# Will this change to a Trainium2 kernel pass its check?

The kernel runs 3 model parts in a row (qwen306, citri, f5) on the 8 cores of one Trainium2 chip. It is written with Tile and Bass and kept as a source tree under src/, which a build step joins into one file. The check builds it, runs it in the instruction-level simulator with the race detector on, and compares the outputs with a reference. The source before the change passes.

## The change

~~~diff
--- a/src/f5/attention.py
+++ b/src/f5/attention.py
@@ -65,21 +65,24 @@
     rope(0)
     rope(1)
     s.ends_at(bias(2, ready[2], 1.0), f["rsA"])
-    s.pe.need(biased[2])
-    turned = s.pe(turn_blocks(s, ar.bank16(5), [cols(f["qb"][:, 2, :], i) for i in range(QT)]))
-    s.act.need(turned)
-    v = s.act(nc.scalar.copy(f["V"][:].rearrange("p i n -> p (i n)"), ar.bank16(5)[:, 0:512]))
-    s.ends_at(v, f["qb"])
     s.ends_at(out[1], f["t1"], f["t2"], f["turn"], f["cosT"], f["sinT"])
     s.ends_at(biased[2], f["bias"], f["qn"])
-    return out[1], v
+    def values():
+        s.pe.need(biased[2])
+        turned = s.pe(turn_blocks(s, ar.bank16(5), [cols(f["qb"][:, 2, :], i) for i in range(QT)]))
+        s.act.need(turned)
+        v = s.act(nc.scalar.copy(f["V"][:].rearrange("p i n -> p (i n)"), ar.bank16(5)[:, 0:512]))
+        s.ends_at(v, f["qb"])
+        return v
+    return out[1], values
 def attention(k):
     nc, f = k.nc, k.f
     with Section(k, "f5_attention") as s:
-        ready = qkv(k, s)
+        rotated, values = qkv(k, s)
+        ready = [rotated]
         def scores(u, acc):
             i, h = u // 2, 64 * (u % 2)
-            s.pe.need(ready[u > 3])
+            s.pe.need(ready[-1])
             return nc.tensor.matmul(acc[:, 0:512], f["qkT"][h : h + 64, 0, 128 * i : 128 * i + 128], f["qkT"][h : h + 64, 1, :], start=True, stop=True)
         def collect(t, acc):
             for h in (0, 64):
@@ -88,8 +91,9 @@
             return m
         room = lambda u: (k.arena.bank(u % 4), (a.exp.get(u - 4),))
         a = Attention(k, s, [QT] * QT, f, 0, scores, collect, room, dve_brings=lambda t: t % 2 == 0, idle=WARM["step"], depth=3)
-        for _ in a.run():
-            pass
+        for u in a.run():
+            if u == 0:
+                ready.append(values())
         s.ends_at(a.score[7], f["qkT"])
         s.ends_at(a.out[3], f["mS"])
         s.sp.need(a.out[3])
~~~

## Review

The diff moves the value transpose and its copy into values(), called in the loop over a.run(), and it changes ready[u > 3] to ready[-1]. This look reads src/f5/attention.py from its first line to line 80: which banks, tiles and waits surround the moved instructions, and what do rsA, qb, bias and qn still have as readers?

~~~text
$ cat -n src/f5/attention.py | sed -n '1,80p'
1	from concourse import mybir
2	from src.common.attend import Attention
3	from src.common.mm import blocks, chain, cols, turn_blocks
4	from src.common.norm import spread_rstd
5	from src.common.order import Section
6	from src.common.warm import warm
7	from src.f5.setup import scale_weights
8	from src.f5.config import EPS, KT, QT, SCALE, WARM, source
9	ALU, ACT = mybir.AluOpType, mybir.ActivationFunctionType
10	def centre(k):
11	    nc, f, ar = k.nc, k.f, k.arena
12	    with Section(k, "f5_centre") as s:
13	        for i in range(2):
14	            three = slice(3 * i, 3 * i + 3)
15	            m = s.dve(nc.vector.scalar_tensor_tensor(out=f[f"hS{i}"][:], in0=ar.bank(2)[:, 0:64].unsqueeze(1).to_broadcast([128, 3, 64]), scalar=-1.0, in1=k.t["y1T"][:, three, 0:64], op0=ALU.mult, op1=ALU.add))
16	            s.ends_at(m, f[f"hS{i}"])
17	        s.ends_at(m, ar.psum[1], k.t["y1T"])
18	def norm(k):
19	    nc, f, ar = k.nc, k.f, k.arena
20	    with Section(k, "f5_norm") as s:
21	        sq = [s.act(nc.scalar.activation(f["sq"][:, 3 * i : 3 * i + 3, :], f[f"hS{i}"][:], ACT.Square)) for i in range(2)]
22	        wide, m = spread_rstd(k, s, [f["sq"][:, i % 6, :] for i in range(KT)], [sq[i % 6 // 3] for i in range(KT)], 64, 1.0, EPS, 7, f["rs"], f["dg"], WARM["power"], 4)
23	        warm(k, s, WARM["norm"], 4)
24	        s.act.need(m)
25	        m = s.act(nc.scalar.copy(f["rsS"][:], wide))
26	        s.ends_at(m, f["rsS"], f["sq"], ar.psum[3], f["hS0"], f["hS1"])
27	        marks = [s.dve(nc.vector.tensor_scalar(out=f["xb"][:, i, :], in0=k.t["y1T"][:, source(i), 0:64], scalar1=f["mb"][:, i : i + 1], scalar2=None, op0=ALU.add)) for i in range(KT)]
28	        s.ends_at(marks[-1], f["xb"], f["mb"], k.t["y1T"])
29	        scale_weights(k, s)
30	def qkv(k, s):
31	    nc, f, c, ar = k.nc, k.f, k.consts, k.arena
32	    item, loaded = k.stream.use(s, "fqkv")
33	    warm(k, s, WARM["gather"], 5)
34	    s.pe.need(loaded)
35	    rstd = f["rsA"][:].rearrange("p r t -> p (r t)")
36	    biased, out = [], []
37	    def project(j, half):
38	        pairs = [(cols(blocks(item.t, KT)[:, 3 * half + kk, :], j), f[f"hA{half}"][:, :, kk, :]) for kk in range(3)]
39	        return chain(s, ar.bank(j), pairs, first=half == 0, more=half == 0)
40	    def bias(j, m, scale):
41	        s.dve.need(m)
42	        n = s.dve(nc.vector.tensor_tensor(out=f["qn"][:, j, :], in0=ar.bank(j), in1=rstd, op=ALU.mult))
43	        s.act.need(n)
44	        biased.append(s.act(nc.scalar.activation(f["qb"][:, j, :], f["qn"][:, j, :], ACT.Identity, bias=f["bias"][:, j : j + 1], scale=scale)))
45	        return n
46	    def rope(j):
47	        s.pe.need(biased[j])
48	        m = s.pe(nc.tensor.matmul(ar.bank(3 + j), f["turn"][:], f["qb"][:, j, :], start=True, stop=True))
49	        s.dve.need(biased[j])
50	        a = s.dve(nc.vector.tensor_tensor(out=f["t1"][:, j, :], in0=f["qb"][:, j, :], in1=f["cosT"][:], op=ALU.mult))
51	        s.dve.need(m)
52	        b = s.dve(nc.vector.tensor_tensor(out=f["t2"][:, j, :], in0=ar.bank(3 + j), in1=f["sinT"][:], op=ALU.mult))
53	        s.dve.need(a, b)
54	        out.append(s.dve(nc.vector.tensor_tensor(out=f["qkT"][:, j, :], in0=f["t1"][:, j, :], in1=f["t2"][:, j, :], op=ALU.add)))
55	    first = [project(j, 0) for j in range(3)][-1]
56	    s.ends_at(s.pe(first), f["hA0"])
57	    ready = [s.pe(project(j, 1)) for j in range(2)]
58	    s.sp.need(ready[0])
59	    k.stream.pump(s, "fdown1")
60	    ready.append(s.pe(project(2, 1)))
61	    k.stream.free(s, "fqkv", ready[2])
62	    s.ends_at(ready[2], f["hA1"])
63	    bias(0, ready[0], 1.0)
64	    bias(1, ready[1], SCALE)
65	    rope(0)
66	    rope(1)
67	    s.ends_at(bias(2, ready[2], 1.0), f["rsA"])
68	    s.pe.need(biased[2])
69	    turned = s.pe(turn_blocks(s, ar.bank16(5), [cols(f["qb"][:, 2, :], i) for i in range(QT)]))
70	    s.act.need(turned)
71	    v = s.act(nc.scalar.copy(f["V"][:].rearrange("p i n -> p (i n)"), ar.bank16(5)[:, 0:512]))
72	    s.ends_at(v, f["qb"])
73	    s.ends_at(out[1], f["t1"], f["t2"], f["turn"], f["cosT"], f["sinT"])
74	    s.ends_at(biased[2], f["bias"], f["qn"])
75	    return out[1], v
76	def attention(k):
77	    nc, f = k.nc, k.f
78	    with Section(k, "f5_attention") as s:
79	        ready = qkv(k, s)
80	        def scores(u, acc):
~~~

The printed lines show ar.bank16(5) as the target of the transposes at line 69, and source of the V copy at line 71. biased[2] reads qn and bias, turned reads qb, and v reads bank 5. The end of rsA stands at line 67, the ends of qn and bias at line 74. This look takes the rest of attention: which banks does room use?

~~~text
$ cat -n src/f5/attention.py | sed -n '80,130p'
80	        def scores(u, acc):
81	            i, h = u // 2, 64 * (u % 2)
82	            s.pe.need(ready[u > 3])
83	            return nc.tensor.matmul(acc[:, 0:512], f["qkT"][h : h + 64, 0, 128 * i : 128 * i + 128], f["qkT"][h : h + 64, 1, :], start=True, stop=True)
84	        def collect(t, acc):
85	            for h in (0, 64):
86	                dst = f["mS"][h : h + 64, 2 * t : 2 * t + 2, :].rearrange("p s t -> p (s t)")
87	                m = s.act(nc.scalar.copy(dst, acc[h : h + 64, 2 * h : 2 * h + 128]))
88	            return m
89	        room = lambda u: (k.arena.bank(u % 4), (a.exp.get(u - 4),))
90	        a = Attention(k, s, [QT] * QT, f, 0, scores, collect, room, dve_brings=lambda t: t % 2 == 0, idle=WARM["step"], depth=3)
91	        for _ in a.run():
92	            pass
93	        s.ends_at(a.score[7], f["qkT"])
94	        s.ends_at(a.out[3], f["mS"])
95	        s.sp.need(a.out[3])
96	        k.stream.pump(s, "fdown3")
~~~

The diff calls values() after the first item from a.run(), on the class imported from src.common.attend at line 2. This look opens src/common/attend.py: what has been issued when u == 0 is yielded, which banks does the class take for scores, sums, transposes and outputs, and which instruction reads V?

~~~text
$ cat -n src/common/attend.py | sed -n '1,80p'
1	from src.common.softmax import RowStats, exp_rows, normalize
2	from src.common.warm import warm
3	class Attention:
4	    def __init__(self, k, s, keys, tensors, stats, scores, collect, room=None, ahead=lambda u: True, dve_brings=lambda t: False, idle=0, depth=1):
5	        self.k, self.s, self.keys = k, s, keys
6	        self.prob = tensors["prob0"], tensors["prob1"]
7	        self.probT, self.v, self.stat = (tensors[n] for n in ("probT", "V", "stat"))
8	        self.emit, self.collect, self.room, self.ahead, self.dve_brings, self.idle = scores, collect, room or self.pairs, ahead, dve_brings, idle
9	        self.resumed, self.depth = False, depth
10	        self.rows = RowStats(self.stat[:, stats:], 2 * len(keys))
11	        self.score, self.exp, self.norm, self.turned, self.back, self.mixed, self.out, self.acc, self.chunks = ({} for _ in range(9))
12	    def p(self, u):
13	        return self.prob[u // 2 % 2][:, u % 2, 0 : 128 * self.keys[u // 2]]
14	    def pairs(self, u):
15	        return self.k.arena.psum[u % 2], (self.exp.get(u - 2),)
16	    def scores(self, u):
17	        self.acc[u], ready = self.room(u)
18	        self.s.pe.need(*ready)
19	        self.score[u] = self.s.pe(self.emit(u, self.acc[u]))
20	    def softmax(self, u):
21	        acc = self.acc[u][:, 0 : 128 * self.keys[u // 2]]
22	        self.exp[u] = exp_rows(self.k, self.s, self.rows, u, acc, self.p(u), self.score.get(u), self.turned.get(u // 2 - 2))
23	    def normalize(self, t):
24	        self.norm[t] = normalize(self.k, self.s, self.rows, 2 * t, [self.p(2 * t), self.p(2 * t + 1)], [self.exp.get(2 * t), self.exp.get(2 * t + 1)])
25	    def turn(self, t):
26	        s, chunks = self.s, []
27	        s.pe.need(self.norm.get(t))
28	        for b in range(0, self.keys[t], 4):
29	            bank = self.k.arena.bank16(4 + b // 4)
30	            s.pe.need(*(self.back[o][b // 4] for o in (t - 1, t - 2) if o in self.back and len(self.back[o]) > b // 4))
31	            for kt in range(b, min(b + 4, self.keys[t])):
32	                for h in range(2):
33	                    at = 256 * (kt - b) + 128 * h
34	                    m = self.k.nc.tensor.transpose(bank[:, at : at + 128], self.prob[t % 2][:, h, 128 * kt : 128 * kt + 128], self.k.consts.ident[:])
35	            chunks.append(s.pe(m))
36	        warm(self.k, s, self.idle, 7)
37	        self.turned[t], self.chunks[t] = chunks[-1], chunks
38	    def bring(self, t):
39	        nc, s, self.back[t] = self.k.nc, self.s, []
40	        for b in range(0, self.keys[t], 4):
41	            on_dve = b == 0 and (self.dve_brings(t) or t > len(self.keys) - 3)
42	            mover = s.dve if on_dve else s.act
43	            mover.need(self.chunks[t][b // 4] if t in self.chunks else None, self.mixed.get(t - 2))
44	            end = min(b + 4, self.keys[t])
45	            dst, src = self.probT[:, t % 2, 256 * b : 256 * end], self.k.arena.bank16(4 + b // 4)[:, 0 : 256 * (end - b)]
46	            self.back[t].append(mover(nc.vector.tensor_copy(dst, src) if on_dve else nc.scalar.copy(dst, src)))
47	    def values(self, t):
48	        s, acc = self.s, self.k.arena.bank(6)[:, 0:256]
49	        s.pe.need(self.out.get(t - 1))
50	        for kt in range(self.keys[t]):
51	            s.pe.need(self.back[t][kt // 4] if t in self.back else None)
52	            m = self.k.nc.tensor.matmul(acc, self.v[:, kt, :], self.probT[:, t % 2, 256 * kt : 256 * kt + 256], start=kt == 0, stop=kt == self.keys[t] - 1)
53	        self.mixed[t] = s.pe(m)
54	        warm(self.k, s, self.idle, 7)
55	        s.act.need(self.mixed[t])
56	        self.out[t] = self.collect(t, acc)
57	    def behind(self, t, h):
58	        if t > 0:
59	            self.turn(t - 1) if h else self.normalize(t - 1)
60	        if t > 1:
61	            self.values(t - 2) if h else self.bring(t - 2)
62	    def run(self):
63	        n = len(self.keys)
64	        for u in range(2 * n):
65	            for v in range(u, u + 1 + self.depth):
66	                if v < 2 * n and v not in self.acc and (v == u or self.ahead(v)):
67	                    self.scores(v)
68	            self.softmax(u)
69	            self.behind(u // 2, u % 2)
70	            yield u
71	        self.normalize(n - 1)
72	        self.bring(n - 2)
73	        self.turn(n - 1)
74	        self.bring(n - 1)
75	        self.values(n - 2)
76	        self.values(n - 1)
77	        last = n - 1
78	        self.lists(self.turned[last], *self.prob, self.k.consts.ident)
79	        self.lists(self.mixed[last], self.probT, self.v, self.k.arena.psum[2])
80	        self.lists(self.norm[last], self.stat)
~~~

The lines answer it: run emits scores 0 to 3 before yielding u == 0, since depth is 3, and room sends score 2 to bank 2. Line 42 has DVE read bank 2 into qn after out[1] was emitted, and the removed lead wait on biased[2] preceded scores. V is read in attend.py line 52. Hazards: bank 2 overwritten early, V read early, bank 5, qb's end, a blocked queue. How does src/common/arena.py place banks, and does it order their accesses?

~~~text
$ cat -n src/common/arena.py | sed -n '1,60p'
1	from concourse import mybir
2	BF16, F32 = mybir.dt.bfloat16, mybir.dt.float32
3	P = 128
4	RING = 126 * 1024
5	KEEP = RING
6	WORK = KEEP + 8192
7	TOTAL = 207 * 1024
8	class Arena:
9	    def __init__(self, nc, stack):
10	        self.nc = nc
11	        self.base = (nc.sbuf_base + 31) // 32 * 32
12	        stack.enter_context(nc.sbuf_tensor("arena", [P, TOTAL], mybir.dt.uint8))
13	        self.placed = {}
14	        self.warm = self.at("warm", [P, 512], BF16, KEEP + 4480)
15	        self.psum = [nc.alloc_psum_tensor(f"pair{i}", [P, 1024], F32) for i in range(4)]
16	    def at(self, name, shape, dtype, offset):
17	        size = 4 if dtype == F32 else 2
18	        for n in shape[1:]:
19	            size *= n
20	        assert offset + size <= TOTAL, (name, offset, size)
21	        t = self.nc.alloc_sbuf_tensor_at(name, list(shape), dtype, offset=self.base + offset)
22	        self.placed[name] = t
23	        return t
24	    def plan(self, table, prefix, base=WORK):
25	        return {n: self.at(f"{prefix}_{n}", shape, dtype, base + off) for n, (off, shape, dtype) in table.items()}
26	    def bank(self, i):
27	        return self.psum[i // 2][:, (i % 2) * 512 : (i % 2 + 1) * 512]
28	    def bank16(self, i):
29	        return self.bank(i).bitcast(BF16)
~~~

Section comes from src.common.order, imported at line 5 of src/f5/attention.py, and its need decides whether the score on PE waits for DVE. Which lines of src/common/order.py define need, the engine call and ends_at?

~~~text
$ grep -rnE 'class |def |add_|dep|wait' src/common/order.py
2:class Mark(NamedTuple):
5:class Lane:
6:    def __init__(self, engine, sem):
8:    def __call__(self, inst):
12:    def need(self, *marks):
15:                self.engine.wait_ge(m.lane.sem, m.n)
17:class Section:
18:    def __init__(self, kit, name):
26:    def __enter__(self):
30:    def dma(self, sem, out, in_, engine=None):
35:    def ends_at(self, mark, *tensors):
38:    def __exit__(self, *exc):
~~~

src/common/arena.py lines 26 to 27 answer the placement: bank 2 is the first half of psum[1], and nothing there orders accesses. The grep shows need calls wait_ge at order.py line 15. This look reads that file whole: what does a need of out[1] cover on DVE, and do Section or Lane order anything not stated by need?

~~~text
$ cat -n src/common/order.py | sed -n '1,60p'
1	from typing import NamedTuple
2	class Mark(NamedTuple):
3	    lane: object
4	    n: int
5	class Lane:
6	    def __init__(self, engine, sem):
7	        self.engine, self.sem, self.n, self.seen = engine, sem, 0, {}
8	    def __call__(self, inst):
9	        inst.then_inc(self.sem, 1)
10	        self.n += 1
11	        return Mark(self, self.n)
12	    def need(self, *marks):
13	        for m in marks:
14	            if m is not None and self.seen.get(m.lane, 0) < m.n:
15	                self.engine.wait_ge(m.lane.sem, m.n)
16	                self.seen[m.lane] = m.n
17	class Section:
18	    def __init__(self, kit, name):
19	        self.kit, self.name, nc = kit, name, kit.nc
20	        self.pe = Lane(nc.tensor, kit.sems["pe"])
21	        self.act = Lane(nc.scalar, kit.sems["act"])
22	        self.dve = Lane(nc.vector, kit.sems["dve"])
23	        self.pool = Lane(nc.gpsimd, kit.sems["pool"])
24	        self.sp = Lane(nc.sync, kit.sems["sp"])
25	        self.dmas, self.ends, self.done = {}, {}, {}
26	    def __enter__(self):
27	        self.guard = self.kit.tc.tile_critical(name=self.name, done=self.done)
28	        self.guard.__enter__()
29	        return self
30	    def dma(self, sem, out, in_, engine=None):
31	        lane = self.dmas.setdefault(id(sem), Lane(None, sem))
32	        (engine or self.kit.nc.sync).dma_start(out=out, in_=in_).then_inc(sem, 16)
33	        lane.n += 16
34	        return Mark(lane, lane.n)
35	    def ends_at(self, mark, *tensors):
36	        for t in tensors:
37	            self.ends[id(t)] = (t, mark)
38	    def __exit__(self, *exc):
39	        if exc[0] is None:
40	            for t, mark in self.ends.values():
41	                self.done.setdefault((mark.lane.sem, mark.n), []).append(t[:])
42	            for lane in (self.pe, self.act, self.dve, self.pool, self.sp, *self.dmas.values()):
43	                if lane.n:
44	                    self.done.setdefault((lane.sem, lane.n), [])
45	        return self.guard.__exit__(*exc)
~~~

For the hazard that a softmax or a helper adds a wait on PE before score 2, or one on Act or DVE that blocks, exp_rows at attend.py line 22 matters. Which lines of src/common/softmax.py issue instructions or needs, and on which engine?

~~~text
$ grep -rnE . src/common/softmax.py
1:from concourse import mybir
2:ALU, ACT, AX = mybir.AluOpType, mybir.ActivationFunctionType, mybir.AxisListType
3:class RowStats:
4:    def __init__(self, ap, n):
5:        self.nm, self.total, self.rinv = (ap[:, n * i : n * i + n] for i in range(3))
6:def exp_rows(k, s, st, u, scores, p, written, p_free):
7:    col = lambda ap: ap[:, u : u + 1]
8:    s.dve.need(written)
9:    m = s.dve(k.nc.vector.tensor_reduce(out=col(st.nm), in_=scores, axis=AX.X, op=ALU.max, negate=True))
10:    s.act.need(m, p_free)
11:    return s.act(k.nc.scalar.activation(p, scores, ACT.Exp, bias=col(st.nm), accum_out=col(st.total)))
12:def normalize(k, s, st, u, blocks, ready):
13:    nc, n = k.nc, len(blocks)
14:    s.dve.need(*ready)
15:    m = s.dve(nc.vector.reciprocal(out=st.rinv[:, u : u + n], in_=st.total[:, u : u + n]))
16:    s.dve.need(m)
17:    for j, p in enumerate(blocks):
18:        m = s.dve(nc.vector.tensor_scalar(out=p, in0=p, scalar1=st.rinv[:, u + j : u + j + 1], scalar2=None, op0=ALU.mult))
19:    return m
~~~

The moved code calls turn_blocks, and score 0 to 3 come after project, which calls chain; both are imported from src.common.mm. Do turn_blocks and chain add waits on PE, or only instructions?

~~~text
$ grep -rnE . src/common/mm.py
1:def chain(s, acc, pairs, ready=None, first=True, more=False):
2:    for i, (lhs, rhs) in enumerate(pairs):
3:        if ready:
4:            s.pe.need(ready[i])
5:        m = s.kit.nc.tensor.matmul(acc, lhs, rhs, start=first and i == 0, stop=not more and i == len(pairs) - 1)
6:    return m
7:def blocks(t, k):
8:    return t[:].rearrange("p (k n) -> p k n", k=k)
9:def cols(ap, i, n=128):
10:    return ap[:, n * i : n * i + n]
11:def turn_blocks(s, bank, sources):
12:    at = 0
13:    for x in sources:
14:        rows, width = x.shape[1], x.shape[0]
15:        m = s.kit.nc.tensor.transpose(bank[0:rows, at : at + width], x, s.kit.consts.ident[0:width, 0:width])
16:        at += width
17:    return m
~~~

Order.py lines 12 to 16 emit a wait for each mark given whose count the lane has not yet waited for, and nothing else; softmax.py needs touch DVE and Act; mm.py adds no wait in turn_blocks. DVE counts in qkv: two bias steps, three per rope, so out[1] is 8 and the bank 2 read is 9. Open: memory of qb, qn, prob0, V and stat. Which offsets do these tiles have in src/f5?

~~~text
$ grep -rnE '"(qb|qn|rsA|prob0|prob1|probT|V|stat|mS|qkT|bias|t1|t2|turn|cosT|sinT)"|QT =|QT,|plan\(' src/f5
src/f5/config.py:3:QT = POS // 128
src/f5/setup.py:11:    a = s.pool(nc.gpsimd.memset(f["turn"][:], 0.0))
src/f5/setup.py:15:        half = f["turn"][:].rearrange("p (i e) -> p i e", e=2)[:, :, odd]
src/f5/setup.py:21:    for j, n in enumerate(("cosT", "sinT")):
src/f5/setup.py:26:    s.ends_at(turn, f["turn"])
src/f5/setup.py:27:    s.ends_at(m, f["spread"], f["cnat"], f["c32"], f["cosT"], f["sinT"], ar.psum[3])
src/f5/setup.py:74:        m = s.dve(nc.vector.tensor_scalar(out=f["bias"][:, j : j + 1], in0=acc[:, j : j + 1], scalar1=c.col(f"f5_b_{n}"), scalar2=scale, op0=ALU.add, op1=ALU.mult))
src/f5/setup.py:75:    s.ends_at(m, f["bias"], k.arena.psum[1], c.cols[2])
src/f5/plan.py:4:    "turn": (5504, [P, P], BF16),
src/f5/plan.py:5:    "cosT": (6144, [P, 512], BF16),
src/f5/plan.py:6:    "sinT": (7168, [P, 512], BF16),
src/f5/plan.py:18:    "bias": (59296, [P, 3], F32),
src/f5/plan.py:28:    "rsA": (2048, [P, 8, 64], F32),
src/f5/plan.py:30:    "qn": (36864, [P, 3, 512], F32),
src/f5/plan.py:31:    "qb": (16384, [P, 3, 512], BF16),
src/f5/plan.py:32:    "t1": (59392, [P, 2, 512], BF16),
src/f5/plan.py:33:    "t2": (61440, [P, 2, 512], BF16),
src/f5/plan.py:34:    "qkT": (63488, [P, 2, 512], BF16),
src/f5/plan.py:35:    "V": (65536, [P, 4, 128], BF16),
src/f5/plan.py:38:    "probT": (24576, [P, 2, 1024], BF16),
src/f5/plan.py:39:    "stat": (28672, [P, 32], F32),
src/f5/plan.py:40:    "mS": (28800, [P, 8, 64], BF16),
src/f5/attention.py:8:from src.f5.config import EPS, KT, QT, SCALE, WARM, source
src/f5/attention.py:35:    rstd = f["rsA"][:].rearrange("p r t -> p (r t)")
src/f5/attention.py:42:        n = s.dve(nc.vector.tensor_tensor(out=f["qn"][:, j, :], in0=ar.bank(j), in1=rstd, op=ALU.mult))
src/f5/attention.py:44:        biased.append(s.act(nc.scalar.activation(f["qb"][:, j, :], f["qn"][:, j, :], ACT.Identity, bias=f["bias"][:, j : j + 1], scale=scale)))
src/f5/attention.py:48:        m = s.pe(nc.tensor.matmul(ar.bank(3 + j), f["turn"][:], f["qb"][:, j, :], start=True, stop=True))
src/f5/attention.py:50:        a = s.dve(nc.vector.tensor_tensor(out=f["t1"][:, j, :], in0=f["qb"][:, j, :], in1=f["cosT"][:], op=ALU.mult))
src/f5/attention.py:52:        b = s.dve(nc.vector.tensor_tensor(out=f["t2"][:, j, :], in0=ar.bank(3 + j), in1=f["sinT"][:], op=ALU.mult))
src/f5/attention.py:54:        out.append(s.dve(nc.vector.tensor_tensor(out=f["qkT"][:, j, :], in0=f["t1"][:, j, :], in1=f["t2"][:, j, :], op=ALU.add)))
src/f5/attention.py:67:    s.ends_at(bias(2, ready[2], 1.0), f["rsA"])
src/f5/attention.py:69:    turned = s.pe(turn_blocks(s, ar.bank16(5), [cols(f["qb"][:, 2, :], i) for i in range(QT)]))
src/f5/attention.py:71:    v = s.act(nc.scalar.copy(f["V"][:].rearrange("p i n -> p (i n)"), ar.bank16(5)[:, 0:512]))
src/f5/attention.py:72:    s.ends_at(v, f["qb"])
src/f5/attention.py:73:    s.ends_at(out[1], f["t1"], f["t2"], f["turn"], f["cosT"], f["sinT"])
src/f5/attention.py:74:    s.ends_at(biased[2], f["bias"], f["qn"])
src/f5/attention.py:83:            return nc.tensor.matmul(acc[:, 0:512], f["qkT"][h : h + 64, 0, 128 * i : 128 * i + 128], f["qkT"][h : h + 64, 1, :], start=True, stop=True)
src/f5/attention.py:86:                dst = f["mS"][h : h + 64, 2 * t : 2 * t + 2, :].rearrange("p s t -> p (s t)")
src/f5/attention.py:90:        a = Attention(k, s, [QT] * QT, f, 0, scores, collect, room, dve_brings=lambda t: t % 2 == 0, idle=WARM["step"], depth=3)
src/f5/attention.py:93:        s.ends_at(a.score[7], f["qkT"])
(41 lines in all)
~~~

The second open matter is whether a warm call puts a wait or a further PE instruction before score 2, as it is called at attention.py line 33 and attend.py line 36. What do the lines of src/common/warm.py issue, and does any of them wait for DVE?

~~~text
$ grep -rnE . src/common/warm.py
1:def warm(k, s, n, bank):
2:    if n:
3:        cols = k.arena.warm[:]
4:        for _ in range(n):
5:            m = k.nc.tensor.matmul(k.arena.bank(bank), cols[:, 0:128], cols, start=True, stop=True)
6:        s.ends_at(s.pe(m), k.arena.warm, k.arena.psum[bank // 2])
~~~

Another route by which PE could wait is k.stream, used at attention.py lines 32, 59 and 61. In qkv pump stands before rope and free follows ready[2]. Which engines do use, pump and free in src/common name, and is PE made to wait for a DVE count there?

~~~text
$ grep -rnE 'def (use|pump|free)|need\(|wait_ge' src/common
src/common/mm.py:4:            s.pe.need(ready[i])
src/common/norm.py:6:        s.pe.need(ready[i * len(ready) // len(tiles)] if ready else None)
src/common/norm.py:13:        s.pe.need(ready[i])
src/common/norm.py:17:    s.dve.need(m)
src/common/norm.py:20:    s.pool.need(m)
src/common/norm.py:24:    s.dve.need(m)
src/common/norm.py:30:    s.pe.need(ready)
src/common/stream.py:28:    def pump(self, s, last, engine=None):
src/common/stream.py:35:                    s.sp.need(before.freed[1])
src/common/stream.py:42:    def use(self, s, name):
src/common/stream.py:46:    def free(self, s, name, mark):
src/common/order.py:12:    def need(self, *marks):
src/common/order.py:15:                self.engine.wait_ge(m.lane.sem, m.n)
src/common/consts.py:25:        s.pool.need(filled)
src/common/consts.py:29:        s.dve.need(m)
src/common/consts.py:47:        s.pe.need(*ready)
src/common/consts.py:50:        s.dve.need(done)
src/common/consts.py:53:            s.dve.need(mark)
src/common/attend.py:18:        self.s.pe.need(*ready)
src/common/attend.py:27:        s.pe.need(self.norm.get(t))
src/common/attend.py:30:            s.pe.need(*(self.back[o][b // 4] for o in (t - 1, t - 2) if o in self.back and len(self.back[o]) > b // 4))
src/common/attend.py:43:            mover.need(self.chunks[t][b // 4] if t in self.chunks else None, self.mixed.get(t - 2))
src/common/attend.py:49:        s.pe.need(self.out.get(t - 1))
src/common/attend.py:51:            s.pe.need(self.back[t][kt // 4] if t in self.back else None)
src/common/attend.py:55:        s.act.need(self.mixed[t])
src/common/softmax.py:8:    s.dve.need(written)
src/common/softmax.py:10:    s.act.need(m, p_free)
src/common/softmax.py:14:    s.dve.need(*ready)
src/common/softmax.py:16:    s.dve.need(m)
~~~

The greps show warm issues matmuls without a wait, and in src/common/stream.py the only need is on SP, so nothing there holds PE for DVE. The tile grep put qn, qb, V, probT and stat in src/f5/plan.py but did not show prob0 and prob1. Since exp of block 0 now precedes the transpose of qb, where do prob0 and prob1 lie against qb and qn?

~~~text
$ cat -n src/f5/plan.py | sed -n '26,50p'
26	    **{f"hS{i}": (7168 + 384 * i, [P, 3, 64], BF16) for i in range(2)},
27	    "rsS": (7936, [P, 64], F32),
28	    "rsA": (2048, [P, 8, 64], F32),
29	    **{f"hA{i}": (22880 + 3072 * i, [P, 8, 3, 64], BF16) for i in range(2)},
30	    "qn": (36864, [P, 3, 512], F32),
31	    "qb": (16384, [P, 3, 512], BF16),
32	    "t1": (59392, [P, 2, 512], BF16),
33	    "t2": (61440, [P, 2, 512], BF16),
34	    "qkT": (63488, [P, 2, 512], BF16),
35	    "V": (65536, [P, 4, 128], BF16),
36	    "dg": (70912, [P, 64], F32),
37	    **{f"prob{i}": (20480 + 2048 * i, [P, 2, 512], BF16) for i in range(2)},
38	    "probT": (24576, [P, 2, 1024], BF16),
39	    "stat": (28672, [P, 32], F32),
40	    "mS": (28800, [P, 8, 64], BF16),
41	    "mA": (29824, [P, 8, 64], BF16),
42	    "x2": (30848, [P, 8, 64], F32),
43	    "h2": (66816, [P, 8, 64], BF16),
44	    "hid": (67840, [P, 16, 64], BF16),
45	    "y2T": (69888, [P, 8, 64], BF16),
46	    "x16": (71168, [P, 8, 64], BF16),
47	    **{f"y2all{i}": (36864 + 4096 * i, [64, 8, WIDE], BF16) for i in range(PARTS)},
48	}
49	def loads(ins):
50	    def cut(k, a=0, b=None):
~~~

Plan.py line 31 puts qb at 16384 with 3 x 512 x 2 = 3072 bytes, ending at 19456; line 37 starts prob0 at 20480 and prob1 at 22528, and qn starts at 36864. So exp does not touch qb or qn. The hazard left firing is bank 2: score 2 waits for DVE count 8, the reader is count 9. Does the check report that pair?

## Verdict

1. The change moves the PE wait on biased[2], the transposes and the V copy from qkv to after run yields u == 0.
2. Before, PE waited for biased[2] (attention.py:68) ahead of each score. biased[2] follows the DVE read of bank 2 (lines 42-44), so that wait also guarded bank 2.
3. Now run with depth=3 emits scores 0 to 3 first (attend.py:65-67). Score 2 goes to bank 2 (attention.py:89), and a.exp.get(-2) is None, so room adds no wait. Its wait is out[1]: DVE count 2 + 3 + 3 = 8 (lines 42, 50, 52, 54). The read of bank 2 by bias(2) is count 9. Lane.need adds nothing more (order.py:12-16), arena.py:26-27 is only a slice of psum[1]. PE may overwrite bank 2 while DVE reads it: this fires.
4. Banks 0, 1, 3: their DVE reads are counts 1, 2 and 4, within 8. Closed.
5. V: score 4 onward waits for v through ready[-1], and values reads V later on PE (attend.py:52). Closed. Bank 5: with four key blocks turn uses bank 4 alone (attend.py:28-29). Closed.
6. Memory: qb 16384-19456, prob0 from 20480, qn from 36864 (plan.py:30-37). qb ends at v. Closed.
7. Deadlock: the transposes wait for biased[2], which waits for DVE 9, which waits for ready[2], issued earlier on PE. DVE and Act do not wait for the transposes before that. Closed.
The bank 2 race weighs most: data race.

Forecast: data race.

## The check

~~~text
tile_stack_qwen306_citri_f5.py: 34 modules, 1764 lines
E   concourse.bass_interp.WorkerRaceCondition: Worker process crashed during simulation: 1 (exit code 1), 2 (exit code 1), 4 (exit code 1), 5 (exit code 1), 6 (exit code 1), 7 (exit code 1), 8 (exit code 1)
E   Worker 1 raised bass_rust.PsumBankConflict: PSUM bank conflict (core 0): PE WRITE(pair1) and the earlier DVE READ(pair1) both use PSUM bank 2, partitions 0-31, and nothing orders them: the earlier instruction is DVE instruction #390 and engine PE is only synchronized with DVE instructions through #389. Two engines may not access one 2048-byte PSUM bank within the same 32-partition quadrant at the same time, reads included and whether or not their bytes overlap (here partitions 0-127 on DVE and 0-127 on PE): the bank is one single-ported RAM per partition and the hardware does not arbitrate. On trn2 the NEFF runs to completion and NRT reports TRAINIUM_NC_ERROR_TYPE_PSUM_COLLISION (NRT_EXEC_COMPLETED_WITH_ERR, code 1004), a colliding read can return corrupted data and a colliding Activation or DVE write is mostly dropped; measured for every pairing of a PE write, an Activation read or write and a DVE read or write in one block, clean across quadrants and across banks. Order the two with a semaphore wait, or put them on different banks. (neuron-cc's scheduler fences such pairs, in a
E   Prior Instruction I-7194 : DVE TensorTensor out=[dt.float32@timed_kernel/f_qn_221_set+1024:[[1536, 128], [1, 512]]] in=[dt.float32@pair1_set:[[1024, 128], [1, 512]], dt.float32@timed_kernel/f_rsA_218_set:[[512, 128], [1, 512]]] op=AluOpType.mult  update:S[lane_dve]++1 layer=timed_kernel
E   Current Instruction I-7200 :  PE Matmult out=[dt.float32@pair1_set:[[1024, 128], [1, 512]]] in=[dt.bfloat16@timed_kernel/f_qkT_225_set+512:[[1024, 64], [1, 512]], dt.bfloat16@timed_kernel/f_qkT_225_set+128:[[1024, 64], [1, 128]]] start_tensor_calc=True stop_tensor_calc=True tile_size=(64, 128) tile_position=(0, 0)  update:S[lane_pe]++1 layer=timed_kernel
E   Prior READ AP: PhysicalAccessPattern(ap=[[1024, 128], [1, 512]], offset=0, dtype=dt.float32, dynamic_ap_info=None, memref='pair1', memsetref='pair1_set', shape_register=None, bass_ap=None)
E   Current WRITE AP: PhysicalAccessPattern(ap=[[1024, 128], [1, 512]], offset=0, dtype=dt.float32, dynamic_ap_info=None, memref='pair1', memsetref='pair1_set', shape_register=None, bass_ap=None)
E   Prior Instruction Traceback:
E     File "test_sim_stack_qwen306_citri_f5.py", line 1161, in test_tile_stack_qwen306_citri_f5
E       _rtest()
E     File "test_sim_stack_qwen306_citri_f5.py", line 867, in test_tile_stack_qwen306_citri_f5
E       _ret = tile_stack_qwen306_citri_f5_kernel(tc, ins, outs)
E     File "src/main.py:12, in tile_stack_qwen306_citri_f5_kernel
E       schedule__run(common_kit__Kit(tc, ins, outs, stack))
E     File "src/schedule.py:33, in schedule__run
E       schedule__f5(k)
E     File "src/schedule.py:77, in schedule__f5
E       f5_attention__attention(k)
E     File "src/f5/attention.py:81, in f5_attention__attention
E       rotated, values = f5_attention__qkv(k, s)
E     File "src/f5/attention.py:67, in f5_attention__qkv
E       s.ends_at(bias(2, ready[2], 1.0), f["rsA"])
E     File "src/f5/attention.py:42, in bias
E       n = s.dve(nc.vector.tensor_tensor(out=f["qn"][:, j, :], in0=ar.bank(j), in1=rstd, op=f5_attention__ALU.mult))
E   Current Instruction Traceback:
E     File "test_sim_stack_qwen306_citri_f5.py", line 1161, in test_tile_stack_qwen306_citri_f5
E       _rtest()
E     File "test_sim_stack_qwen306_citri_f5.py", line 867, in test_tile_stack_qwen306_citri_f5
E       _ret = tile_stack_qwen306_citri_f5_kernel(tc, ins, outs)
E     File "src/main.py:12, in tile_stack_qwen306_citri_f5_kernel
E       schedule__run(common_kit__Kit(tc, ins, outs, stack))
E     File "src/schedule.py:33, in schedule__run
E       schedule__f5(k)
E     File "src/schedule.py:77, in schedule__f5
E       f5_attention__attention(k)
E     File "src/f5/attention.py:94, in f5_attention__attention
E       for u in a.run():
E     File "src/common/attend.py:67, in run
E       self.scores(v)
E     File "src/common/attend.py:19, in scores
E       self.score[u] = self.s.pe(self.emit(u, self.acc[u]))
E     File "src/f5/attention.py:86, in scores
E       return nc.tensor.matmul(acc[:, 0:512], f["qkT"][h : h + 64, 0, 128 * i : 128 * i + 128], f["qkT"][h : h + 64, 1, :], start=True, stop=True)
E   (The other workers' errors are in this exception's `raised`, and on stderr.)
1 failed
~~~

## Finding the cause

The check answered yes: a PSUM bank conflict on bank 2 between the DVE read at attention.py line 42 for bias(2) and the PE write of a score, with PE synchronised only through the preceding DVE instruction. Does the kernel pass once the bank 2 score waits for the DVE mark of bias(2), while scores 0 and 1 stay ahead of it?

The message names PSUM bank 2: DVE instruction #390 reads it and a PE matmul writes it, while PE is synchronised only through DVE #389. The read is the tensor_tensor of bias(2) in qkv (attention.py:42, called at line 67), DVE count 9 of the section. The write is score 2, which room places in bank 2. Score 2 waits for out[1], count 8, and a.exp.get(-2) adds no wait. Formerly PE waited for biased[2] before its transposes, and so before each score; biased[2] follows count 9. The change moved that wait into values(), called after u == 0 is yielded, by which time run with depth=3 has emitted scores 0 to 3. The cure hands the mark of bias(2) to room, for u > 1.

~~~diff
--- a/src/f5/attention.py
+++ b/src/f5/attention.py
@@ -64,7 +64,8 @@
     bias(1, ready[1], SCALE)
     rope(0)
     rope(1)
-    s.ends_at(bias(2, ready[2], 1.0), f["rsA"])
+    drained = bias(2, ready[2], 1.0)
+    s.ends_at(drained, f["rsA"])
     s.ends_at(out[1], f["t1"], f["t2"], f["turn"], f["cosT"], f["sinT"])
     s.ends_at(biased[2], f["bias"], f["qn"])
     def values():
@@ -74,11 +75,11 @@
         v = s.act(nc.scalar.copy(f["V"][:].rearrange("p i n -> p (i n)"), ar.bank16(5)[:, 0:512]))
         s.ends_at(v, f["qb"])
         return v
-    return out[1], values
+    return out[1], drained, values
 def attention(k):
     nc, f = k.nc, k.f
     with Section(k, "f5_attention") as s:
-        rotated, values = qkv(k, s)
+        rotated, drained, values = qkv(k, s)
         ready = [rotated]
         def scores(u, acc):
             i, h = u // 2, 64 * (u % 2)
@@ -89,7 +90,7 @@
                 dst = f["mS"][h : h + 64, 2 * t : 2 * t + 2, :].rearrange("p s t -> p (s t)")
                 m = s.act(nc.scalar.copy(dst, acc[h : h + 64, 2 * h : 2 * h + 128]))
             return m
-        room = lambda u: (k.arena.bank(u % 4), (a.exp.get(u - 4),))
+        room = lambda u: (k.arena.bank(u % 4), (a.exp.get(u - 4), drained if u > 1 else None))
         a = Attention(k, s, [QT] * QT, f, 0, scores, collect, room, dve_brings=lambda t: t % 2 == 0, idle=WARM["step"], depth=3)
         for u in a.run():
             if u == 0:
~~~

The check likely passes. Score 2 now waits for DVE count 9, the read of bank 2, so the conflict is ordered. Scores 0 and 1 still need only out[1], and the value transposes stay behind the first scores. No cycle arises, since bias(2) on DVE waits for ready[2] of PE, which was issued earlier.

~~~text
tile_stack_qwen306_citri_f5.py: 34 modules, 1765 lines
Relative error of output 0 in the simulator: 3.079e-03
Relative error of output 1 in the simulator: 3.588e-03
Relative error of output 2 in the simulator: 4.451e-03
1 passed
~~~

The fix was run again with one part left out at a time (lines of the changed kernel):
- src/f5/attention.py:67: needed; without it: E   NameError: name 'drained' is not defined
- src/f5/attention.py:77: needed; without it: E   ValueError: not enough values to unpack (expected 3, got 2)
- src/f5/attention.py:81: needed; without it: E   ValueError: too many values to unpack (expected 2)
- src/f5/attention.py:92: needed; without it: E   concourse.bass_interp.WorkerRaceCondition: Worker process crashed during simulation: 1 (exit code 1), 2 (exit code 1), 4 (exit code 1), 6 (exit code 1), 7 (exit code 1)

## Why

In src/f5/attention.py, bias(2) reads PSUM bank 2 on DVE into qn, after the instruction marked out[1]. Before the change, PE waited for biased[2], which follows that read, ahead of each score. The change moved this wait into values(), called once run yields u == 0; with depth=3, scores 0 to 3 are emitted by then. Score 2 writes bank 2, with PE's waits on DVE reaching only out[1]. The check reported a PSUM bank conflict: DVE instruction #390 read the bank, PE was synchronised only through #389. With room also asking for the mark of bias(2) from score 2 on, the check passed; without that line it raised WorkerRaceCondition again.

In this kernel, score 2 conflicted when PE's waits on DVE reached only out[1], and held when PE first waited for biased[2] or the mark of bias(2).

Read before the verdict: src/f5/attention.py:1-80, src/f5/attention.py:80-130, src/common/attend.py:1-80, src/common/arena.py:1-60, src/common/order.py:1-60, src/f5/plan.py:26-50.
